# Will this change to a Trainium2 kernel pass its check?

The kernel runs 3 model parts in a row (pythia410, gru, glmedge) on the 8 cores of one Trainium2 chip. It is written with Tile and Bass and kept as a source tree under src/, which a build step joins into one file. The check builds it, runs it in the instruction-level simulator with the race detector on, and compares the outputs with a reference. The source before the change passes.

## The change

~~~diff
--- a/src/common/arena.py
+++ b/src/common/arena.py
@@ -13,6 +13,8 @@
                 raise ValueError(f"{name} and {other} share bytes in one phase")
         self.regions.append((name, at, at + size, life))
         return self.nc.alloc_sbuf_tensor_at(name, [P, *shape[1:]] if shape[0] == P else list(shape), dtype, offset=self.base + at)
+    def at(self, name):
+        return next(lo for other, lo, _, _ in self.regions if other == name)
     def table(self, prefix, rows, at, life=(0, 9)):
         out = {}
         for name, shape, dtype, *own in rows:
--- a/src/glmedge/loads.py
+++ b/src/glmedge/loads.py
@@ -5,14 +5,16 @@
     m.cs_in = [stream.load(m.csb[r:64:2, a:a + 1], i[k].rearrange("o n -> n o"), m.cs_clear)
                for a, k in enumerate(("cos", "sin")) for r in range(2)]
 def keys(m, stream, i, q):
-    src = i["k_past"].rearrange("b o (j s) e -> s (b o) j e", s=P)[:, 4 * q:4 * q + 4]
+    src = i["k_past"].rearrange("b o (s j) e -> s (b o) j e", s=P)[:, 4 * q:4 * q + 4]
     m.kc_in[q] = stream.load(m.kc[:, q % 2], src, m.kc_free[q % 2])
 def values(m, stream, i):
-    src = i["v_past"].rearrange("b o (j s) e -> s (b o) j e", s=P)
+    src = i["v_past"].rearrange("b o (s j) e -> s (b o) j e", s=P)
     m.vc_in = [stream.load(m.vc[:, 12 * a:12 * a + 12], src[:, 12 * a:12 * a + 12]) for a in range(2)]
-def weights(m, stream, i, *free):
-    w = {k: i[k].rearrange("(k p) c -> p k c", p=P) for k in ("w_q", "w_k", "w_v", "w_o")}
-    m.wkv_in = [stream.load(m.wkv[:, :, 0:P], w["w_k"], *free), stream.load(m.wkv[:, :, P:2 * P], w["w_v"])]
-    m.wq_in = [stream.load(m.wq[:, 8 * a:8 * a + 8, :], w["w_q"][:, 8 * a:8 * a + 8, :]) for a in range(2)]
-    m.wo_in = stream.load(m.wo[:], w["w_o"])
+def kv_weights(m, stream, i):
+    m.wkv_in = [stream.load(m.wkv[:, :, a * P:(a + 1) * P], i[k].rearrange("(k p) c -> p k c", p=P)) for a, k in enumerate(("w_k", "w_v"))]
+def q_weights(m, stream, i, *free):
+    src = i["w_q"].rearrange("(k p) c -> p k c", p=P)
+    m.wq_in = [stream.load(m.wq[:, 8 * a:8 * a + 8, :], src[:, 8 * a:8 * a + 8, :], *free) for a in range(2)]
+def out_weights(m, stream, i, *free):
+    m.wo_in = stream.load(m.wo[:], i["w_o"].rearrange("(k p) c -> p k c", p=P), *free)
 
--- a/src/glmedge/plan.py
+++ b/src/glmedge/plan.py
@@ -3,19 +3,18 @@
 from src.glmedge.config import B, G, KT
 BG = B * G
 def early():
-    return [("kT", (P, B, 2, P), BF16), ("vc", (P, B, 2, P), BF16), ("kc", (P, 2, 4, 2, P), BF16), ("csb", (P, 2), BF16),
+    return [("wkv", (P, KT, 256), BF16), ("kT", (P, B, 2, P), BF16), ("vc", (P, B, 2, P), BF16), ("kc", (P, 2, 4, 2, P), BF16), ("csb", (P, 2), BF16),
             ("csf", (P, 2), F32), ("swap", (P, 64, 2), BF16), ("rt", (P, P), BF16), ("sel", (BG, B), BF16), ("one", (P, 1), F32), ("ident32", (P, P), F32),
             ("yg", (P, CORES, 48), BF16), ("y", (P, CORES, B), BF16), ("sqy", (P, CORES, B), BF16), ("h", (P, KT, B), BF16),
-            ("rs", (P, 4, B), F32), ("qkv", (P, 6, B), BF16), ("qT", (P, B, G), BF16), ("kn", (P, B), BF16), ("vn", (B, P), BF16),
+            ("rs", (P, 3, B), F32), ("qkv", (P, 6, B), BF16), ("qT", (P, B, G), BF16), ("kn", (P, B), BF16), ("vn", (B, P), BF16),
             ("pr", (P, B, G), F32), ("sT", (P, 2, BG), F32), ("mx", (BG, 2), F32), ("p", (BG, 257), F32), ("den", (BG, 2), F32),
             ("pb", (BG, 257), BF16), ("pn", (BG, B), BF16), ("pT", (P, 2, BG), BF16), ("pnT", (B, BG), BF16),
             ("mixb", (P, G, B), BF16), ("mixg", (P, CORES, BG), BF16), ("y2T", (P, 2, 48), BF16), ("y2b", (48, 256), BF16)]
-def late():
-    return [("wq", (P, KT, 512), BF16), ("wkv", (P, KT, 256), BF16), ("wo", (P, KT, 256), BF16)]
-def place(arena, at, late_at):
+def place(arena, at):
     t, end = arena.table("e", early(), at)
-    u, _ = arena.table("e", late(), late_at, (5, 9))
-    m = SimpleNamespace(**t, **u)
+    t["wq"] = arena.place("e_wq", (P, KT, 512), BF16, arena.at("p_wqkv"), (4, 9))
+    t["wo"] = arena.place("e_wo", (P, KT, 256), BF16, arena.at("p_wup"), (5, 9))
+    m = SimpleNamespace(**t)
     m.kc_in, m.kc_free = {}, [None] * 2
     return m, end
 
--- a/src/glmedge/project.py
+++ b/src/glmedge/project.py
@@ -16,7 +16,7 @@
     pe.wait(a)
     a = pe.mark(chain(pe, bank.f32(B), [(k.avg[:], m.sqy[:, i, :]) for i in range(CORES)]))
     dve.wait(a)
-    read, m.rs_in = rsqrt(dve, m.rs[:, 3, :], bank.f32(B), EPS, [m.rs[:, i, :] for i in range(3)])
+    read, m.rs_in = rsqrt(dve, m.rs[:, 2, :], bank.f32(B), EPS, [m.rs[:, i, :] for i in range(3)])
     bank.free = (read,)
     yield
 def project(L, m, ring):
@@ -30,7 +30,7 @@
         yield
     a = pe.mark(ins)
     dve.wait(a, m.rs_in)
-    m.qkv_in = dve.mark(dve.eng.tensor_tensor(m.qkv[:], out, m.rs[:, 3, :].unsqueeze(1).to_broadcast([P, 6, B]), op=ALU.mult))
+    m.qkv_in = dve.mark(dve.eng.tensor_tensor(m.qkv[:], out, m.rs[:, 2, :].unsqueeze(1).to_broadcast([P, 6, B]), op=ALU.mult))
     bank.free = (m.qkv_in,)
     yield
 def rotate(L, m, k, ring):
--- a/src/gru/mlp.py
+++ b/src/gru/mlp.py
@@ -32,10 +32,10 @@
     b = pe.mark(chain(pe, bank.f32(n), [(k.avg[:], m.sq[:, i, 0:n]) for i in range(KT)]))
     yield
     dve.wait(b)
-    read, r = rsqrt(dve, m.rs[:, 3, 0:n], bank.f32(n), EPS, [m.rs[:, i, 0:n] for i in range(3)])
+    read, r = rsqrt(dve, m.rs[:, 2, 0:n], bank.f32(n), EPS, [m.rs[:, i, 0:n] for i in range(3)])
     bank.free = (read,)
     dve.wait(r)
-    m.norm_in = dve.mark(dve.eng.tensor_tensor(sq, c, m.rs[:, 3, 0:n].unsqueeze(1).to_broadcast([P, KT, n]), op=ALU.mult))
+    m.norm_in = dve.mark(dve.eng.tensor_tensor(sq, c, m.rs[:, 2, 0:n].unsqueeze(1).to_broadcast([P, KT, n]), op=ALU.mult))
     yield
 def widen(L, m, ring, X, s0, s1):
     pe, act, n = L.pe, L.act, (s1 - s0) * B
--- a/src/gru/plan.py
+++ b/src/gru/plan.py
@@ -7,7 +7,7 @@
             ("wdn", (P, 2 * KT, P), BF16), ("brow", (1, 3, P), BF16), ("h0", (B, 9, P), BF16), ("hT", (P, STEPS + 1, KT, B), BF16),
             ("th", (P, 2 * B), F32), ("mine", (P, 2, B), BF16), *gates, ("bup", (P, 2), F32),
             ("x1", (P, STEPS * B), F32), ("x1b", (P, P), BF16), ("xa", (P, KT, P), BF16), ("cc", (P, KT, P), BF16),
-            ("sq", (P, KT, P), BF16), ("rs", (P, 4, P), F32), ("hid", (P, 2, P), BF16), ("hg", (P, CORES, 2, P), BF16),
+            ("sq", (P, KT, P), BF16), ("rs", (P, 3, P), F32), ("hid", (P, 2, P), BF16), ("hg", (P, CORES, 2, P), BF16),
             ("y1b", (P, P), BF16), ("rows", (P, P), BF16)]
 def place(arena, at):
     t, end = arena.table("g", table(), at)
--- a/src/main.py
+++ b/src/main.py
@@ -29,10 +29,9 @@
         A = Arena(nc, base)
         fixed, at = A.table("k", consts.table() + vector_table(), 0)
         w.k = SimpleNamespace(**fixed)
-        front = at
         w.p, _, at = p_plan.place(A, at)
         w.g, at = g_plan.place(A, at)
-        w.e, at = e_plan.place(A, at, front)
+        w.e, at = e_plan.place(A, at)
         print("arena end", at, "of", SIZE)
         banks = all_banks(nc, stack)
         w.ring, w.g.banks = Ring(banks[0:6]), banks[6:8]
--- a/src/pythia410/ln.py
+++ b/src/pythia410/ln.py
@@ -1,7 +1,7 @@
 from src.common.names import ALU, BF16, P
 from src.common.norms import rsqrt
 from src.common.pe import turn
-from src.pythia410.config import EPS, KT, XR
+from src.pythia410.config import EPS, KT, XR, D
 def ln(L, m, k, ring, c):
     pe, act, dve = L.pe, L.act, L.dve
     e = dve.eng
@@ -25,7 +25,7 @@
         pe.wait(a, k.ready)
         tx = bank.bf16(BF16, KT, P)
         for i in range(KT):
-            ins = turn(pe, tx[:, i, :], m.xh[:, j, i * P:(i + 1) * P], k.ident)
+            ins = turn(pe, tx[:, i, :], m.xh[:, j, i:D:KT], k.ident)
         m.xh_free[j] = b = pe.mark(ins)
         act.wait(b, m.xT_free[c % 2])
         m.xT_in[t] = act.mark(act.eng.copy(m.xT[:, c % 2, :, j * P:(j + 1) * P], tx))
--- a/src/pythia410/loads.py
+++ b/src/pythia410/loads.py
@@ -1,20 +1,20 @@
 from src.common.names import P, bass
 from src.pythia410.config import NT, XR
-def vectors(v, stream, i):
-    for name in ("g_a", "b_a", "g_m", "b_m", "b_up", "b_o", "b_down"):
-        v.load(stream, "p_" + name, i[name][:])
+def vectors(m, stream, i):
+    cols = (("g_a", 0, 8), ("b_a", 8, 8), ("g_m", 16, 8), ("b_m", 24, 8), ("b_up", 32, 4), ("b_o", 36, 1), ("b_down", 37, 1))
+    m.vec_in = [stream.load(m.vecb[:, at:at + n], i[name].rearrange("(p k) -> p k", p=P)) for name, at, n in cols]
 def small(m, stream, i):
     for a, k in enumerate(("b_q", "b_k", "b_v")):
         m.brow_in = stream.load(m.brow[:, a, :], i[k].rearrange("(o p) -> o p", o=1))
         m.brow_ins = getattr(m, "brow_ins", []) + [m.brow_in]
-    m.cs_in = [stream.load(m.cs[:, a], i[k].rearrange("(t p) n -> p t n", p=P)) for a, k in enumerate(("cos", "sin"))]
+    m.csr_in = [stream.load(m.csr[:, a, :], i[k].rearrange("(t p) n -> t (p n)", p=P)) for a, k in enumerate(("cos", "sin"))]
 def x_tile(m, stream, i, t):
     m.x_in[t] = stream.load(m.xin[:, t % XR, :], i["x"][t * P:(t + 1) * P, :], m.x_free.get(t - XR))
 def qkv_weights(m, stream, i):
-    m.wqkv_in = [stream.load(m.wqkv[:, :, a * P:(a + 1) * P], i[k].rearrange("(k p) c -> p k c", p=P)) for a, k in enumerate(("w_q", "w_k", "w_v"))]
+    m.wqkv_in = [stream.load(m.wqkv[:, :, a * P:(a + 1) * P], i[k].rearrange("(p k) c -> p k c", p=P)) for a, k in enumerate(("w_q", "w_k", "w_v"))]
 def up_weights(m, stream, i):
-    m.wup_in = [stream.load(m.wup[:, 4 * a:4 * a + 4, :], i["w_up"].rearrange("(k p) c -> p k c", p=P)[:, 4 * a:4 * a + 4, :]) for a in range(2)]
+    m.wup_in = [stream.load(m.wup[:, 4 * a:4 * a + 4, :], i["w_up"].rearrange("(p k) c -> p k c", p=P)[:, 4 * a:4 * a + 4, :]) for a in range(2)]
 def down_weights(m, stream, i, pid):
-    m.wdn_in = [stream.load(m.wo[:], i["w_o"][:, :]), stream.load(m.wdn[:], i["w_down"].rearrange("(k p) c -> p k c", p=P))]
+    m.wdn_in = [stream.load(m.wo[:], i["w_o"][:, :]), stream.load(m.wdn[:], i["w_down"].rearrange("(p k) c -> p k c", p=P))]
     m.xc_in = stream.load(m.xc[:], i["x"].rearrange("(t p) c -> p t c", p=P)[:, :, bass.ds(pid * P, P)])
 
--- a/src/pythia410/plan.py
+++ b/src/pythia410/plan.py
@@ -2,21 +2,22 @@
 from src.common.names import BF16, CORES, F32, P
 from src.pythia410.config import CH, D, KT, NT, T, XR
 def front():
-    return [("wqkv", (P, KT, 384), BF16), ("xin", (P, XR, D), BF16), ("xh", (P, 2, D), BF16), ("xT", (P, 2, KT, CH), BF16),
+    return [("wqkv", (P, KT, 384), BF16, (0, 3)), ("xin", (P, XR, D), BF16, (0, 3)), ("xh", (P, 2, D), BF16, (0, 3)), ("xT", (P, 2, KT, CH), BF16),
             ("wup", (P, KT, 512), BF16), ("xb", (P, 2, 2, CH), BF16), ("sq", (P, 2, 2, CH), BF16), ("tn", (P, 2, 2, CH), BF16)]
 def back():
     return [("bqkv", (P, 6, 64), F32), ("brow", (1, 3, P), BF16), ("bup", (P, 4), F32), ("bout", (P, 1), F32),
-            ("cs", (P, 2, NT, 8), BF16), ("st", (P, 2, 2, 6), F32), ("mv", (P, 2, 2), F32), ("rs", (P, 2), F32), ("sc", (P, 3, 2), F32),
+            ("vecb", (P, 38), BF16), ("vec", (P, 38), F32), ("cs", (P, 2, 8, NT), BF16), ("st", (P, 2, 2, 6), F32), ("mv", (P, 2, 2), F32), ("rs", (P, 2), F32), ("sc", (P, 3, 2), F32),
             ("fr", (P, 2, 4, 16), F32), ("m4", (P, 2, 4, 4, 8), F32), ("qb", (P, 2, 4, 64), BF16),
             ("wdn", (P, 4, D), BF16), ("wo", (P, D), BF16), ("qk", (66, 4, T), BF16), ("va", (P, NT, 2, 65), BF16),
             ("mx", (P, 2, 2, 4), F32), ("nm", (P, 2, 2), BF16), ("pT", (P, 4, NT, P), BF16), ("rc", (P, 2, 2), F32),
             ("mix", (P, 2, 2, 64), BF16), ("mixT", (P, 2, CH), BF16), ("hid", (P, 2, 4, CH), BF16),
-            ("part", (P, CORES, CH), BF16), ("recv", (P, CORES, CH), BF16), ("a4", (P, 4, CH), F32), ("a2", (P, 2, CH), F32),
+            ("part", (P, CORES, CH), BF16, (1, 5)), ("recv", (P, CORES, CH), BF16), ("a4", (P, 4, CH), F32), ("a2", (P, 2, CH), F32),
             ("xc", (P, NT, P), BF16), ("y0T", (P, CH), BF16), ("odd", (P, 4, P), BF16), ("rowsT", (P, 2, P), BF16),
             ("xg", (P, CORES, 512), BF16)]
 def place(arena, at):
     f, mid = arena.table("p", front(), at, (0, 4))
     b, end = arena.table("p", back(), mid, (0, 5))
+    b["csr"] = arena.place("p_csr", (NT, 2, 1024), BF16, at=arena.at("p_part"), life=(0, 0))
     m = SimpleNamespace(**f, **b)
     m.x_in, m.x_free, m.xh_free, m.xT_in, m.xT_free = {}, {}, [None] * 2, {}, [None] * 2
     m.qb_free, m.qk_in, m.v_in, m.nm_in, m.nm_free, m.pT_in, m.pT_free = [None] * 2, {}, {}, {}, [None] * 2, {}, [None] * 4
--- a/src/pythia410/prepare.py
+++ b/src/pythia410/prepare.py
@@ -1,6 +1,6 @@
 from src.common.names import ALU, BF16, P
-from src.common.pe import chain
-from src.pythia410.config import KT, T
+from src.common.pe import chain, turn
+from src.pythia410.config import KT, NT, T
 def constants(L, m, k):
     g = L.pool.eng
     a = L.pool.mark(g.memset(m.va[:, :, :, 64:65], 1.0))
@@ -9,33 +9,47 @@
     m.ones_in = L.pool.mark(g.affine_select(m.qk[64:66, 2:4, :], m.qk[64:66, 2:4, :], pattern=[[-1, 2], [0, T]],
                                             compare_op=ALU.is_equal, fill=0.0, base=0, channel_multiplier=1))
     L.pool.wait(m.ones_in)
-def qkv(L, m, v, k, ring):
+def angles(L, m, k, ring):
     pe, dve = L.pe, L.dve
     bank = ring.take(pe)
-    pe.wait(v.ready, *m.wqkv_in, *m.brow_ins)
+    pe.wait(k.ready, *m.csr_in)
+    out = bank.bf16(BF16, 16, NT)
+    for a in range(2):
+        for n in range(8):
+            ins = turn(pe, out[:, 8 * a + n, :], m.csr[:, a, n:1024:8], k.ident)
+    a = pe.mark(ins)
+    dve.wait(a)
+    m.cs_in = dve.mark(dve.eng.tensor_copy(m.cs[:].rearrange("p a n t -> p (a n) t"), out))
+    bank.free = (m.cs_in,)
+def qkv(L, m, k, ring):
+    pe, dve = L.pe, L.dve
+    dve.wait(*m.vec_in)
+    m.vec_ready = dve.mark(dve.eng.tensor_copy(m.vec[:], m.vecb[:]))
+    bank = ring.take(pe)
+    pe.wait(k.ready, *m.vec_in, *m.wqkv_in, *m.brow_ins)
     out = bank.f32(384)
-    chain(pe, out, [(v.bf16("p_b_a", j).to_broadcast([P, P]), m.wqkv[:, j, :]) for j in range(KT)], last=False)
+    chain(pe, out, [(m.vecb[:, 8 + j:9 + j].to_broadcast([P, P]), m.wqkv[:, j, :]) for j in range(KT)], last=False)
     a = pe.mark(chain(pe, out, [(k.ones[0:1, :], m.brow[:].rearrange("o a p -> o (a p)"))], first=False))
-    dve.wait(a)
+    dve.wait(a, m.vec_ready)
     for j in range(KT):
-        dve.eng.tensor_scalar(m.wqkv[:, j, :], m.wqkv[:, j, :], v.f32("p_g_a", j), None, op0=ALU.mult)
+        dve.eng.tensor_scalar(m.wqkv[:, j, :], m.wqkv[:, j, :], m.vec[:, j:j + 1], None, op0=ALU.mult)
     m.wqkv_ready = dve.mark(dve.eng.tensor_copy(m.bqkv[:].rearrange("p a e -> p (a e)"), out))
     bank.free = (m.wqkv_ready,)
-def up(L, m, v, ring):
+def up(L, m, ring):
     pe, dve = L.pe, L.dve
     bank = ring.take(pe)
-    pe.wait(v.ready, *m.wup_in)
+    pe.wait(*m.wup_in)
     out = bank.f32(4)
     for h in range(4):
-        ins = chain(pe, out[:, h:h + 1], [(m.wup[:, j, h * P:(h + 1) * P], v.bf16("p_b_m", j)) for j in range(KT)])
+        ins = chain(pe, out[:, h:h + 1], [(m.wup[:, j, h:512:4], m.vecb[:, 24 + j:25 + j]) for j in range(KT)])
     a = pe.mark(ins)
     dve.wait(a)
-    b = dve.mark(dve.eng.tensor_tensor(m.bup[:], out, v.f32("p_b_up", 0, 4), op=ALU.add))
-    dve.eng.tensor_tensor(m.bout[:], v.f32("p_b_o"), v.f32("p_b_down"), op=ALU.add)
+    b = dve.mark(dve.eng.tensor_tensor(m.bup[:], out, m.vec[:, 32:36], op=ALU.add))
+    dve.eng.tensor_tensor(m.bout[:], m.vec[:, 36:37], m.vec[:, 37:38], op=ALU.add)
     bank.free = (b,)
     dve.wait(b)
     dve.eng.tensor_scalar(m.bup[:], m.bup[:], 0.5, None, op0=ALU.mult)
     for j in range(KT):
-        ins = dve.eng.tensor_scalar(m.wup[:, j, :], m.wup[:, j, :], v.f32("p_g_m", j), None, op0=ALU.mult)
+        ins = dve.eng.tensor_scalar(m.wup[:, j, :], m.wup[:, j, :], m.vec[:, 16 + j:17 + j], None, op0=ALU.mult)
     m.wup_ready = dve.mark(ins)
 
--- a/src/pythia410/rope.py
+++ b/src/pythia410/rope.py
@@ -2,8 +2,8 @@
 def rope(pool, m, t, j, ready):
     g = pool.eng
     lo, hi = m.fr[:, j, :, 0:8], m.fr[:, j, :, 8:16]
-    cos, sin = (m.cs[:, a, t, :].unsqueeze(1).to_broadcast([P, 4, 8]) for a in (0, 1))
-    pool.wait(ready, *m.cs_in)
+    cos, sin = (m.cs[:, a, :, t].unsqueeze(1).to_broadcast([P, 4, 8]) for a in (0, 1))
+    pool.wait(ready, m.cs_in)
     for a, (u, w) in enumerate(((lo, cos), (hi, sin), (hi, cos), (lo, sin))):
         ins = g.tensor_tensor(m.m4[:, j, a], u, w, op=ALU.mult)
     x = pool.mark(ins)
--- a/src/pythia410/up.py
+++ b/src/pythia410/up.py
@@ -11,7 +11,7 @@
         pe.wait(m.xT_in[2 * c + 1], m.wup_ready)
         for a in range(2):
             h = 2 * hh + a
-            ins = chain(pe, s[:, a, :], [(m.wup[:, i, h * P:(h + 1) * P], m.xT[:, c % 2, i, :]) for i in range(KT)])
+            ins = chain(pe, s[:, a, :], [(m.wup[:, i, h:512:4], m.xT[:, c % 2, i, :]) for i in range(KT)])
             if a == 0:
                 yield
         done = pe.mark(ins)
--- a/src/schedule.py
+++ b/src/schedule.py
@@ -20,7 +20,7 @@
     L, S, Q, k, v, p, g, e = w.L, w.S, w.Q, w.k, w.v, w.p, w.g, w.e
     e_prepare.tables(L, e)
     prepare.constants(L, p, k)
-    loads.vectors(v, Q, w.pi)
+    loads.vectors(p, Q, w.pi)
     g_loads.vectors(v, Q, w.gi, w.pid)
     e_loads.vectors(v, Q, w.ei)
     loads.small(p, Q, w.pi)
@@ -33,9 +33,10 @@
     g_loads.recurrent(g, S, w.gi, w.pid)
     g_loads.mlp(g, S, w.gi)
     e_loads.values(e, S, w.ei)
+    prepare.qkv(L, p, k, w.ring)
+    prepare.angles(L, p, k, w.ring)
     v.turn(L, w.ring.take(L.pe), k.ident, k.ready)
-    prepare.qkv(L, p, v, k, w.ring)
-    prepare.up(L, p, v, w.ring)
+    prepare.up(L, p, w.ring)
     run(g_prepare.state(L, g, k, w.ring), g_prepare.mlp(L, g, v, w.ring), e_prepare.rotation(L, e, k))
 def front(w, c):
     L, p, ring = w.L, w.p, w.ring
@@ -82,7 +83,9 @@
         run(front(w, c), back(w, c), close(w, c))
     run(glm_keys(w))
     p = w.p
-    e_loads.weights(w.e, w.S, w.ei, p.xT_free[0], p.xT_free[1], p.wqkv_done, p.xh_free[0], p.xh_free[1], p.xb_free[0], p.xb_free[1])
+    e_loads.kv_weights(w.e, w.S, w.ei)
+    e_loads.q_weights(w.e, w.S, w.ei, p.wqkv_done, *p.xh_free)
+    e_loads.out_weights(w.e, w.S, w.ei, p.xT_free[0])
     for s in range(8):
         run(gru_step(w, s))
     for n in range(5):
~~~

## Review

The question for src/schedule.py is in what order each engine and stream receives its work.

~~~text
$ cat -n src/schedule.py | sed -n '1,80p'
1	from src.common.names import BF16, F32, P
2	from src.common.weave import run
3	from src.glmedge import attend as e_attend
4	from src.glmedge import loads as e_loads
5	from src.glmedge import prepare as e_prepare
6	from src.glmedge import project as e_project
7	from src.glmedge.output import output
8	from src.gru import loads as g_loads
9	from src.gru import mlp as g_mlp
10	from src.gru import prepare as g_prepare
11	from src.gru import steps
12	from src.gru.config import GROUPS
13	from src.pythia410 import attend, loads, prepare
14	from src.pythia410.down import down
15	from src.pythia410.ln import ln
16	from src.pythia410.qkv import qkv
17	from src.pythia410.total import total
18	from src.pythia410.up import up
19	def begin(w):
20	    L, S, Q, k, v, p, g, e = w.L, w.S, w.Q, w.k, w.v, w.p, w.g, w.e
21	    e_prepare.tables(L, e)
22	    prepare.constants(L, p, k)
23	    loads.vectors(v, Q, w.pi)
24	    g_loads.vectors(v, Q, w.gi, w.pid)
25	    e_loads.vectors(v, Q, w.ei)
26	    loads.small(p, Q, w.pi)
27	    e_loads.angles(e, Q, w.ei)
28	    for t in range(3):
29	        loads.x_tile(p, S, w.pi, t)
30	    loads.qkv_weights(p, S, w.pi)
31	    loads.up_weights(p, S, w.pi)
32	    loads.down_weights(p, S, w.pi, w.pid)
33	    g_loads.recurrent(g, S, w.gi, w.pid)
34	    g_loads.mlp(g, S, w.gi)
35	    e_loads.values(e, S, w.ei)
36	    v.turn(L, w.ring.take(L.pe), k.ident, k.ready)
37	    prepare.qkv(L, p, v, k, w.ring)
38	    prepare.up(L, p, v, w.ring)
39	    run(g_prepare.state(L, g, k, w.ring), g_prepare.mlp(L, g, v, w.ring), e_prepare.rotation(L, e, k))
40	def front(w, c):
41	    L, p, ring = w.L, w.p, w.ring
42	    for t in range(2 * c, min(2 * c + 2, 10)):
43	        if t not in p.x_in:
44	            loads.x_tile(p, w.S, w.pi, t)
45	    yield from ln(L, p, w.k, ring, c)
46	    yield from qkv(L, p, w.k, ring, c)
47	    yield from up(L, p, ring, c)
48	def back(w, c):
49	    L, p, ring = w.L, w.p, w.ring
50	    for f in (attend.peaks, attend.shift, attend.weights, attend.mix):
51	        for t in (2 * c, 2 * c + 1):
52	            yield from f(L, p, w.k, ring, t)
53	    yield from attend.turn_mix(L, p, w.k, ring, c)
54	    yield from down(L, p, ring, w.X, c)
55	def close(w, c):
56	    yield from total(w.L, w.p, w.k, w.ring, w.X, c, w.y0d)
57	def gru_step(w, s):
58	    yield from steps.drive(w.L, w.g, w.k, w.p.xg, w.p.xg_in, s)
59	    yield from steps.step(w.L, w.g, w.X, s)
60	def gru_rows(w, n):
61	    L, g, ring, (s0, s1) = w.L, w.g, w.ring, GROUPS[n]
62	    yield from g_mlp.project(L, g, w.v, ring, w.X, w.p.odd, s0, s1)
63	    yield from g_mlp.norm(L, g, w.k, ring, s0, s1)
64	    yield from g_mlp.widen(L, g, ring, w.X, s0, s1)
65	    yield from g_mlp.narrow(L, g, w.v, w.k, ring, w.X, w.y1d, w.e.yg[:], s0, s1)
66	def glm_keys(w):
67	    for q in range(6):
68	        e_loads.keys(w.e, w.S, w.ei, q)
69	        yield from e_prepare.keys(w.L, w.e, w.k, w.ring, q)
70	def glm(w):
71	    L, e, k, ring = w.L, w.e, w.k, w.ring
72	    yield from e_project.rms(L, e, w.v, k, ring, w.pid, w.g.yg_in)
73	    yield from e_project.project(L, e, ring)
74	    yield from e_project.rotate(L, e, k, ring)
75	    yield from e_attend.scores(L, e, k, ring)
76	    yield from e_attend.soft(L, e, k, ring)
77	    yield from e_attend.mix(L, e, ring, w.X)
78	    yield from output(L, e, k, ring, w.X, w.pid, w.y2d)
79	def everything(w):
80	    begin(w)
~~~

The question for src/common/arena.py is how the arena places a tile, how it checks shared bytes between lifetimes, and whether a four-element row with its own lifetime is supported by the table function.

~~~text
$ cat -n src/common/arena.py | sed -n '1,21p'
1	from math import prod
2	from src.common.names import BYTES, P
3	SIZE = 212800
4	class Arena:
5	    def __init__(self, nc, base):
6	        self.nc, self.base, self.regions = nc, base, []
7	    def place(self, name, shape, dtype, at, life):
8	        size = prod(shape[1:]) * BYTES[dtype]
9	        if at % 32 or at + size > SIZE:
10	            raise ValueError(f"{name}: bytes {at} to {at + size} of {SIZE}")
11	        for other, lo, hi, (first, last) in self.regions:
12	            if at < hi and lo < at + size and first <= life[1] and life[0] <= last:
13	                raise ValueError(f"{name} and {other} share bytes in one phase")
14	        self.regions.append((name, at, at + size, life))
15	        return self.nc.alloc_sbuf_tensor_at(name, [P, *shape[1:]] if shape[0] == P else list(shape), dtype, offset=self.base + at)
16	    def table(self, prefix, rows, at, life=(0, 9)):
17	        out = {}
18	        for name, shape, dtype, *own in rows:
19	            out[name] = self.place(f"{prefix}_{name}", shape, dtype, at, own[0] if own else life)
20	            at += -(-prod(shape[1:]) * BYTES[dtype] // 32) * 32
21	        return out, at
~~~

schedule.py line 36 turns vectors before prepare.qkv, and arena.py line 18 accepts a row with its own lifetime. Three hazards stand out so far: vectors of the first model left unloaded in a shared table, e_wq and e_wo laid over live tiles, and p_csr laid over p_part. How does vectors.py assign rows and count loads?

~~~text
$ cat -n src/common/vectors.py | sed -n '1,26p'
1	from src.common.names import BF16, F32, P
2	from src.common.pe import turn
3	ROWS = 80
4	def table():
5	    return [("rows", (P, P), BF16), ("col", (P, ROWS), F32), ("colb", (P, ROWS), BF16)]
6	class Vectors:
7	    def __init__(self, t):
8	        self.t, self.at, self.n, self.marks = t, {}, 0, []
9	    def load(self, stream, name, src):
10	        n = src.shape[0] // P
11	        self.marks.append(stream.load(self.t.rows[self.n:self.n + n, :], src.rearrange("(k p) -> k p", p=P)))
12	        self.at[name] = self.n
13	        self.n += n
14	    def turn(self, L, bank, ident, ready):
15	        pe, dve = L.pe, L.dve
16	        pe.wait(ready, *self.marks)
17	        out = bank.bf16(BF16, self.n)
18	        m = pe.mark(turn(pe, out, self.t.rows[0:self.n, :], ident))
19	        dve.wait(m)
20	        dve.mark(dve.eng.tensor_copy(self.t.col[:, 0:self.n], out))
21	        self.ready = dve.mark(dve.eng.tensor_copy(self.t.colb[:, 0:self.n], out))
22	        bank.free = (self.ready,)
23	    def f32(self, name, k=0, n=1):
24	        return self.t.col[:, self.at[name] + k:self.at[name] + k + n]
25	    def bf16(self, name, k=0, n=1):
26	        return self.t.colb[:, self.at[name] + k:self.at[name] + k + n]
~~~

vectors.py lines 9 to 13 assign rows in load order and line 18 turns the loaded rows alone, so leaving the first model's vectors out leaves no hole. The question is in up.py where xT_free is set and which reads of wup and xb stand behind it.

~~~text
$ cat -n src/pythia410/up.py | sed -n '1,36p'
1	from math import pi, sqrt
2	from src.common.names import ACT, ALU, P
3	from src.common.pe import chain
4	from src.pythia410.config import CH, KT
5	A = sqrt(2 / pi)
6	def up(L, m, ring, c):
7	    pe, act, dve = L.pe, L.act, L.dve
8	    for hh in range(2):
9	        bank = ring.take(pe)
10	        s = bank.f32(2, CH)
11	        pe.wait(m.xT_in[2 * c + 1], m.wup_ready)
12	        for a in range(2):
13	            h = 2 * hh + a
14	            ins = chain(pe, s[:, a, :], [(m.wup[:, i, h * P:(h + 1) * P], m.xT[:, c % 2, i, :]) for i in range(KT)])
15	            if a == 0:
16	                yield
17	        done = pe.mark(ins)
18	        if hh == 1:
19	            m.xT_free[c % 2] = done
20	        y, q, t = m.xb[:, hh], m.sq[:, hh], m.tn[:, hh]
21	        act.wait(done, m.xb_free[hh])
22	        for a in range(2):
23	            ins = act.eng.activation(y[:, a, :], s[:, a, :], ACT.Identity, bias=m.bup[:, 2 * hh + a:2 * hh + a + 1], scale=0.5)
24	        e = act.mark(ins)
25	        bank.free = (e,)
26	        dve.wait(e)
27	        x = dve.mark(dve.eng.tensor_tensor(q, y, y, op=ALU.mult))
28	        dve.wait(x)
29	        x = dve.mark(dve.eng.tensor_scalar(q, q, 8 * 0.044715 * A, 2 * A, op0=ALU.mult, op1=ALU.add))
30	        dve.wait(x)
31	        x = dve.mark(dve.eng.tensor_tensor(q, q, y, op=ALU.mult))
32	        act.wait(x)
33	        x = act.mark(act.eng.activation(t, q, ACT.Tanh))
34	        dve.wait(x, m.hid_free[c % 2])
35	        m.xb_free[hh] = m.hid_in[c] = dve.mark(dve.eng.scalar_tensor_tensor(m.hid[:, c % 2, 2 * hh:2 * hh + 2, :], t, 1.0, y, op0=ALU.add, op1=ALU.mult))
36	        yield
~~~

The question for src/pythia410/ln.py is which engines read xin and xh, and whether xh_free covers the last read of both.

~~~text
$ cat -n src/pythia410/ln.py | sed -n '1,33p'
1	from src.common.names import ALU, BF16, P
2	from src.common.norms import rsqrt
3	from src.common.pe import turn
4	from src.pythia410.config import EPS, KT, XR
5	def ln(L, m, k, ring, c):
6	    pe, act, dve = L.pe, L.act, L.dve
7	    e = dve.eng
8	    for j in range(2):
9	        x = m.xin[:, (2 * c + j) % XR, :]
10	        dve.wait(m.x_in[2 * c + j])
11	        e.bn_stats(m.st[:, j, 0, :], x[:, 0:512])
12	        a = dve.mark(e.bn_stats(m.st[:, j, 1, :], x[:, 512:1024]))
13	        dve.wait(a)
14	        a = dve.mark(e.bn_aggr(m.mv[:, j, :], m.st[:, j].rearrange("p a s -> p (a s)")))
15	        yield
16	    dve.wait(a)
17	    _, r = rsqrt(dve, m.rs[:], m.mv[:, :, 1], EPS, [m.sc[:, i, :] for i in range(3)])
18	    yield
19	    for j in range(2):
20	        t = 2 * c + j
21	        dve.wait(r, m.xh_free[j])
22	        a = dve.mark(e.tensor_scalar(m.xh[:, j, :], m.xin[:, t % XR, :], m.mv[:, j, 0:1], m.rs[:, j:j + 1], op0=ALU.subtract, op1=ALU.mult))
23	        m.x_free[t] = a
24	        bank = ring.take(pe)
25	        pe.wait(a, k.ready)
26	        tx = bank.bf16(BF16, KT, P)
27	        for i in range(KT):
28	            ins = turn(pe, tx[:, i, :], m.xh[:, j, i * P:(i + 1) * P], k.ident)
29	        m.xh_free[j] = b = pe.mark(ins)
30	        act.wait(b, m.xT_free[c % 2])
31	        m.xT_in[t] = act.mark(act.eng.copy(m.xT[:, c % 2, :, j * P:(j + 1) * P], tx))
32	        bank.free = (m.xT_in[t],)
33	        yield
~~~

The question is where src/pythia410/qkv.py marks wqkv_done, which reads of wqkv stand before it, and how the rotation is called from there.

~~~text
$ cat -n src/pythia410/qkv.py | sed -n '1,31p'
1	from src.common.names import ALU, BF16, P
2	from src.common.pe import chain, turn
3	from src.pythia410.config import KT
4	from src.pythia410.rope import rope
5	def qkv(L, m, k, ring, c):
6	    pe, act, dve = L.pe, L.act, L.dve
7	    add = dve.eng.tensor_tensor
8	    for j in range(2):
9	        t = 2 * c + j
10	        bank = ring.take(pe)
11	        pe.wait(m.xT_in[t], m.wqkv_ready)
12	        a = pe.mark(chain(pe, bank.f32(384), [(m.xT[:, c % 2, i, j * P:(j + 1) * P], m.wqkv[:, i, :]) for i in range(KT)]))
13	        m.wqkv_done = a
14	        s = bank.f32(6, 64)
15	        dve.wait(a, m.qb_free[j])
16	        r = dve.mark(add(m.fr[:, j], s[:, 0:4, 0:16], m.bqkv[:, 0:4, 0:16], op=ALU.add))
17	        q = dve.mark(add(m.qb[:, j, :, 16:64], s[:, 0:4, 16:64], m.bqkv[:, 0:4, 16:64], op=ALU.add))
18	        m.v_in[t] = dve.mark(add(m.va[:, t, :, 0:64], s[:, 4:6, :], m.bqkv[:, 4:6, :], op=ALU.add))
19	        bank.free = (m.v_in[t],)
20	        turned = rope(L.pool, m, t, j, r)
21	        yield
22	        bank = ring.take(pe)
23	        pe.wait(q, turned)
24	        tq = bank.bf16(BF16, 4, P)
25	        for i in range(4):
26	            ins = turn(pe, tq[0:64, i, :], m.qb[:, j, i, :], k.ident)
27	        m.qb_free[j] = b = pe.mark(ins)
28	        act.wait(b)
29	        m.qk_in[t] = act.mark(act.eng.copy(m.qk[0:64, :, t * P:(t + 1) * P], tq[0:64]))
30	        bank.free = (m.qk_in[t],)
31	        yield
~~~

up.py line 19, ln.py line 29 and qkv.py line 13 set the marks that are handed to the weight loads. The sizes in pythia410/plan.py are given by names. The question is what KT, XR, NT, CH, D and T are in src/pythia410/config.py.

~~~text
$ cat -n src/pythia410/config.py | sed -n '1,13p'
1	from src.common.names import ALL
2	T, D, KT = 1280, 1024, 8
3	NT = T // 128
4	CH = 256
5	CHUNKS = T // CH
6	EPS, SCALE = 1e-5, 0.125
7	XR = 3
8	N = "pythia410_"
9	def spec():
10	    cols = {N + k: (None, ALL) for k in ("w_q", "w_k", "w_v", "w_up")}
11	    rows = {N + k: (ALL, None) for k in ("w_o", "w_down")}
12	    vecs = {N + k: (ALL,) for k in ("b_q", "b_k", "b_v", "b_o", "b_up", "b_down")}
13	    return cols | rows | vecs
~~~

The sizes of the third model's tiles hang on its B, G and KT. The question is what src/glmedge/config.py holds for these, so that e_wq, e_wo and e_wkv can be sized against wqkv, xin, xh and wup.

~~~text
$ cat -n src/glmedge/config.py | sed -n '1,7p'
1	from src.common.names import ALL, QUADS
2	B, G, KT = 24, 4, 16
3	EPS, SCALE = 1e-6, 0.088388348
4	N = "glmedge_"
5	def spec():
6	    heads = {N + k: (None, QUADS) for k in ("w_q", "w_k", "w_v")}
7	    return heads | {N + k: ("hbm", QUADS, None, None) for k in ("k_past", "v_past")} | {N + "w_o": (None, ALL)}
~~~

The tile p_csr lies on the bytes of p_part. The question is which engine writes part first in src/pythia410/down.py, on which wait, and whether hid, wo and wdn are read in the order the change gives them.

~~~text
$ cat -n src/pythia410/down.py | sed -n '1,21p'
1	from src.common.names import CORES, P
2	from src.common.pe import chain
3	from src.pythia410.config import CH
4	def down(L, m, ring, X, c):
5	    pe, act, r = L.pe, L.act, c % 2
6	    for dd in range(CORES // 2):
7	        bank = ring.take(pe)
8	        s = bank.f32(2, CH)
9	        pe.wait(m.mixT_in[c], m.hid_in[c], *m.wdn_in)
10	        for a in range(2):
11	            cols = slice((2 * dd + a) * P, (2 * dd + a + 1) * P)
12	            ins = chain(pe, s[:, a, :], [(m.wo[:, cols], m.mixT[:, r, :])] + [(m.wdn[:, i, cols], m.hid[:, r, i, :]) for i in range(4)])
13	            if a == 0:
14	                yield
15	        b = pe.mark(ins)
16	        act.wait(b, m.part_sent)
17	        m.part_in[c] = act.mark(act.eng.copy(m.part[:, 2 * dd:2 * dd + 2, :], s))
18	        bank.free = (m.part_in[c],)
19	        yield
20	    m.mixT_free[r] = m.hid_free[r] = b
21	    m.recv_in[c], m.part_sent = X.part.swap(m.recv[:], m.part[:], "R p S t -> S p R t", m.part_in[c], m.xg_in.get(c - 1))
~~~

The arena end must be summed. From the plans, front is 38912, the new back 71936 and the new early 47328 bytes, 158176 of 212800. What do the tiles of src/gru/plan.py, with their 32-byte rounding, add to that?

~~~text
$ cat -n src/gru/plan.py | sed -n '1,17p'
1	from types import SimpleNamespace
2	from src.common.names import BF16, CORES, F32, P
3	from src.gru.config import B, KT, STEPS
4	def table():
5	    gates = [(k, (P, B), F32) for k in ("rb", "nt", "z", "u", "v", "w", "state")]
6	    return [("win", (P, KT, 3, P), BF16), ("wbk", (P, KT, 3, P), BF16), ("wo", (P, KT, P), BF16), ("wup", (P, KT, 2 * P), BF16),
7	            ("wdn", (P, 2 * KT, P), BF16), ("brow", (1, 3, P), BF16), ("h0", (B, 9, P), BF16), ("hT", (P, STEPS + 1, KT, B), BF16),
8	            ("th", (P, 2 * B), F32), ("mine", (P, 2, B), BF16), *gates, ("bup", (P, 2), F32),
9	            ("x1", (P, STEPS * B), F32), ("x1b", (P, P), BF16), ("xa", (P, KT, P), BF16), ("cc", (P, KT, P), BF16),
10	            ("sq", (P, KT, P), BF16), ("rs", (P, 4, P), F32), ("hid", (P, 2, P), BF16), ("hg", (P, CORES, 2, P), BF16),
11	            ("y1b", (P, P), BF16), ("rows", (P, P), BF16)]
12	def place(arena, at):
13	    t, end = arena.table("g", table(), at)
14	    m = SimpleNamespace(**t)
15	    m.bank_free, m.sent, m.state_in, m.th_free, m.h_in = [None] * 2, [None] * 2, None, None, {}
16	    m.x1b_sent = m.hid_sent = m.rows_sent = m.yg_sent = None
17	    return m, end
~~~

The second model's table needs its batch and step count. The question is what B, KT, STEPS and GROUPS are in src/gru/config.py.

~~~text
$ cat -n src/gru/config.py | sed -n '1,7p'
1	from src.common.names import ALL
2	STEPS, B, KT = 8, 64, 8
3	GROUPS = ((0, 1), (1, 3), (3, 5), (5, 7), (7, 8))
4	EPS = 1e-5
5	N = "gru_"
6	def spec():
7	    return {N + k: (None, ALL) for k in ("w_o", "w_mup", "w_mdown")} | {N + k: (ALL,) for k in ("b_o", "b_mup", "b_mdown")}
~~~

The constants lie at the start of the arena. The question is which tiles and sizes src/common/consts.py puts there, and in what type the identity is made.

~~~text
$ cat -n src/common/consts.py | sed -n '1,14p'
1	from src.common.names import ALU, BF16, FAR, P
2	def table():
3	    return [("ident", (P, P), BF16), ("ones", (P, P), BF16), ("avg", (P, P), BF16), ("mask", (P, 2, P), BF16)]
4	def make(L, k):
5	    pool = L.pool
6	    g = pool.eng
7	    marks = [pool.mark(g.memset(k.ident[:], 0.0)), pool.mark(g.memset(k.mask[:], 0.0))]
8	    g.memset(k.ones[:], 1.0)
9	    g.memset(k.avg[:], 1.0 / 1024)
10	    pool.wait(*marks)
11	    g.affine_select(k.ident[:], k.ident[:], pattern=[[-1, P]], compare_op=ALU.not_equal, fill=1.0, base=0, channel_multiplier=1)
12	    for a, s in ((0, 1), (1, -1)):
13	        ins = g.affine_select(k.mask[:, a, :], k.mask[:, a, :], pattern=[[-s, P]], compare_op=ALU.is_ge, fill=FAR, base=0, channel_multiplier=s)
14	    return pool.mark(ins)
~~~

gru sums to 52512 and constants with vectors to 2016, so 158176+52512+2016=212704 of 212800 fits. Strided columns as PE operands remain; this stays open, likely harmless. Does the changed kernel pass the check?

## Verdict

1. The change permutes the first model's contraction rows, loads its vectors directly, moves wkv to own bytes, keeps e_wq and e_wo over the older tiles they already covered, and lays p_csr over p_part.
2. Space: 38912+71936+47328 for p and e, 52512 for gru, 2016 for constants and vectors give 212704 of 212800.
3. e_wq, 16*512*2=16384, covers exactly wqkv 6144, xin 6144, xh 4096. qkv.py line 13 marks the last wqkv read; ln.py lines 22 to 29 carry the xin read through PE into xh_free. Both slots' marks are handed to the load.
4. e_wo, 8192, covers exactly wup. Chunk 4 is even, so xT_free[0] (up.py lines 17 to 19) follows the last wup read. The dropped xb waits guard no shared byte.
5. p_csr and p_part are 4096 each. The PE turns in angles precede the PE mark that down.py line 16 awaits before writing part.
6. vectors.py lines 9 to 13 number rows by loading.
7. Layouts agree: xh columns i:D:8 with "(p k)" weights, and hidden 4p+h with wdn.
8. Open: a limit on strided PE operands, the weightiest remaining risk; likely allowed. It comes out as a pass.

Forecast: passes.

## The check

~~~text
tile_stack_pythia410_gru_glmedge.py: 37 modules, 1156 lines
Relative error of output 0 in the simulator: 3.758e-03
Relative error of output 1 in the simulator: 5.037e-03
Relative error of output 2 in the simulator: 6.010e-03
1 passed
~~~

## What the pass rests on

The kernel passed, and the strided operands raised nothing. Marks on one engine's semaphore are dropped once a higher count was seen, so kc_free waits may already cover q_weights. What does src/pythia410/total.py wait for before its transfers?

~~~text
$ cat -n src/pythia410/total.py | sed -n '1,38p'
1	from src.common.names import ALU, BF16, P
2	from src.common.pe import turn
3	from src.pythia410.config import CH
4	def total(L, m, k, ring, X, c, y0d):
5	    pe, act, dve = L.pe, L.act, L.dve
6	    add, e = ALU.add, dve.eng
7	    bank = ring.take(pe)
8	    xT = bank.bf16(BF16, CH)
9	    pe.wait(m.xc_in)
10	    for j in range(2):
11	        ins = turn(pe, xT[:, j * P:(j + 1) * P], m.xc[:, 2 * c + j, :], k.ident)
12	    x = pe.mark(ins)
13	    dve.wait(m.recv_in[c])
14	    a = dve.mark(e.tensor_tensor(m.a4[:], m.recv[:, 0:4, :], m.recv[:, 4:8, :], op=add))
15	    dve.wait(a)
16	    a = dve.mark(e.tensor_tensor(m.a2[:], m.a4[:, 0:2, :], m.a4[:, 2:4, :], op=add))
17	    dve.wait(a)
18	    a = dve.mark(e.scalar_tensor_tensor(m.a4[:, 0, :], m.a2[:, 0, :], m.bout[:], m.a2[:, 1, :], op0=add, op1=add))
19	    dve.wait(a, x, m.y_sent)
20	    y = dve.mark(e.tensor_tensor(m.y0T[:], m.a4[:, 0, :], xT, op=add))
21	    bank.free = (y,)
22	    yield
23	    if c < 4:
24	        dve.wait(y)
25	        o = dve.mark(e.tensor_copy(m.odd[:, c, :], m.y0T[:, 1:CH:2]))
26	        m.xg_in[c], m.odd_sent = X.odd.gather(m.xg[:, :, c * P:(c + 1) * P], m.odd[:, c, :], "R p t -> S p R t", o)
27	    bank = ring.take(pe)
28	    pe.wait(y)
29	    out = bank.bf16(BF16, 2, P)
30	    for j in range(2):
31	        ins = turn(pe, out[:, j, :], m.y0T[:, j * P:(j + 1) * P], k.ident)
32	    m.y_sent = b = pe.mark(ins)
33	    act.wait(b, m.rows_sent)
34	    r = act.mark(act.eng.copy(m.rowsT[:], out))
35	    bank.free = (r,)
36	    yield
37	    dst = y0d[2 * c * P:(2 * c + 2) * P, :].rearrange("(j p) (r c) -> p j r c", p=P, c=P)
38	    m.rows_in[c], m.rows_sent = X.rows.gather(dst, m.rowsT[:], "R p j c -> S p j R c", r)
~~~

A transfer on the sp lane between the last x tile and the weight loads could order them as well. The question is which lane src/common/exchange.py uses for swap, gather and settle, and which waits it puts there.

~~~text
$ cat -n src/common/exchange.py | sed -n '1,20p'
1	class Channel:
2	    def __init__(self, tc, lanes, name, depth=2):
3	        self.pool, self.depth, self.k = lanes.pool, depth, 0
4	        self.arrive = [tc.alloc_semaphore(f"{name}_arrive{i}") for i in range(depth)]
5	        self.sent = [tc.alloc_semaphore(f"{name}_sent{i}") for i in range(depth)]
6	    def gather(self, dst, src, pattern, *after):
7	        return self._send(dst, src, dict(repeat=pattern), after)
8	    def swap(self, dst, src, pattern, *after):
9	        return self._send(dst, src, dict(rearrange=pattern), after)
10	    def _send(self, dst, src, how, after):
11	        g, (turn, i) = self.pool.eng, divmod(self.k, self.depth)
12	        self.k += 1
13	        self.pool.wait(*after)
14	        ins = g.remote_dma_broadcast_einops(dst, src, remote_sem=self.arrive[i], local_sem=self.sent[i], **how)
15	        return (self.arrive[i], 16 * (turn + 1)), (self.sent[i], g.remote_dma_broadcast_local_sem_inc * (turn + 1))
16	    def settle(self, lane):
17	        inc = self.pool.eng.remote_dma_broadcast_local_sem_inc
18	        for i in range(min(self.k, self.depth)):
19	            turns = (self.k - i - 1) // self.depth + 1
20	            lane.wait((self.sent[i], inc * turns), (self.arrive[i], 16 * turns))
~~~

The sp lane must be known in full before one order is taken away. The question is which lines of src use L.sp, nc.sync or a dma_start outside stream.py, and through them could hold the weight loads back.

~~~text
$ grep -rnE 'L\.sp|\bsp\b|nc\.sync|dma_start' src
src/main.py:40:            w.S, w.Q = Stream(tc, L.sp, "w", 12), Stream(tc, L.act, "v", 8)
src/main.py:48:            nc.sync.dma_start(out=o[:, :], in_=d[:, :])
src/common/stream.py:11:        self.lane.eng.dma_start(out=dst, in_=src).then_inc(self.sems[i], 16)
src/common/lanes.py:16:        for k, eng in (("pe", nc.tensor), ("act", nc.scalar), ("dve", nc.vector), ("pool", nc.gpsimd), ("sp", nc.sync)):
~~~

total.py line 38 and exchange.py lines 11 to 14 send from the pool lane, and the grep shows the sp lane issuing transfers through Stream, plus main.py line 48 at the end. So no exchange transfer on the sp lane orders the weights after x tile 9. What happens when the wq loads lose both marks and the keys ahead of them?

The order guards the e_wq bytes: its two halves together lie over p_wqkv, p_xin and p_xh, whose last reads come in chunk 4. It is held by the kc_free marks that glm_keys puts earlier on the sp lane, which count PE work behind chunk 4; wqkv_done and xh_free are lower counts of the same semaphore, so they are dropped there. The patch takes that order away by issuing wq ahead of glm_keys without marks. The lane then waits at most for x_free of tile 6 and older loads, and wq should overwrite bytes that chunk 4, perhaps chunk 3, still reads.

~~~diff
--- a/src/schedule.py
+++ b/src/schedule.py
@@ -81,10 +81,10 @@
     begin(w)
     for c in range(5):
         run(front(w, c), back(w, c), close(w, c))
+    e_loads.q_weights(w.e, w.S, w.ei)
     run(glm_keys(w))
     p = w.p
     e_loads.kv_weights(w.e, w.S, w.ei)
-    e_loads.q_weights(w.e, w.S, w.ei, p.wqkv_done, *p.xh_free)
     e_loads.out_weights(w.e, w.S, w.ei, p.xT_free[0])
     for s in range(8):
         run(gru_step(w, s))
~~~

The build should succeed and the run should stop: likely a read of p_wqkv, p_xin or p_xh is reported as potentially conflicting with e_wq, or the race detector names a RaceCondition on those bytes first.

~~~text
tile_stack_pythia410_gru_glmedge.py: 37 modules, 1156 lines
E   concourse.bass_interp.WorkerRaceCondition: Worker process crashed during simulation: 1 (exit code 1), 2 (exit code 1), 3 (exit code 1), 4 (exit code 1), 5 (exit code 1), 6 (exit code 1), 7 (exit code 1)
E   Worker 1 raised bass_rust.RaceCondition: Single-core race (core 0)
E   WRITE(timed_kernel/e_wq_212) without proper synchronization with prior op READ(timed_kernel/p_wqkv_108) which is PE instruction #584, but this WRITE is only synchronized with PE instructions through #565. The current op is SDMA packets on HWDGE queue of SP (qSPDynamicHW) engines 0,1,2,3,4,5,6,7,8,9,10,11,12,13,14,15 (#34 on engine 0).
E   Prior Instruction I-1643 :  PE Matmult wait:S[lane_act]>=62 out=[dt.float32@bank1_set:[[512, 128], [1, 384]]] in=[dt.bfloat16@timed_kernel/p_wqkv_108_set:[[3072, 128], [1, 384]], dt.bfloat16@timed_kernel/p_xT_111_set+2048:[[4096, 128], [1, 128]]] start_tensor_calc=True stop_tensor_calc=False tile_size=(128, 128) tile_position=(0, 0)  layer=timed_kernel
E   Current Instruction I-2443 :  SP DMACopy wait:S[w10]>=32 out=[dt.bfloat16@timed_kernel/e_wq_212_set:[[8192, 128], [512, 8], [1, 512]]] in=[dt.bfloat16@glmedge_w_q_set:[[512, 128], [65536, 8], [1, 512]]] queue=qSPDynamicHW mode=Copy oob_is_err=True cce_op=AluOpType.bypass single_packet=False ant_dge_precooked=True  update:S[w10]+=16 layer=timed_kernel
E   Prior READ AP: PhysicalAccessPattern(ap=[[3072, 128], [1, 384]], offset=0, dtype=dt.bfloat16, dynamic_ap_info=None, memref='timed_kernel/p_wqkv_108', memsetref='timed_kernel/p_wqkv_108_set', shape_register=None, bass_ap=None)
E   Current WRITE AP: PhysicalAccessPattern(ap=[[8192, 128], [512, 8], [1, 512]], offset=0, dtype=dt.bfloat16, dynamic_ap_info=None, memref='timed_kernel/e_wq_212', memsetref='timed_kernel/e_wq_212_set', shape_register=None, bass_ap=None)
E   Shadow view of prior READ:47
E   Shadow view of current WRITE:846
E   Prior Instruction Traceback:
E     File "test_sim_stack_pythia410_gru_glmedge.py", line 1161, in test_tile_stack_pythia410_gru_glmedge
E       _rtest()
E     File "test_sim_stack_pythia410_gru_glmedge.py", line 867, in test_tile_stack_pythia410_gru_glmedge
E       _ret = tile_stack_pythia410_gru_glmedge_kernel(tc, ins, outs)
E     File "src/main.py:44, in tile_stack_pythia410_gru_glmedge_kernel
E       schedule__everything(w)
E     File "src/schedule.py:83, in schedule__everything
E       common_weave__run(schedule__front(w, c), schedule__back(w, c), schedule__close(w, c))
E     File "src/common/weave.py:3, in common_weave__run
E       for _ in s:
E     File "src/schedule.py:47, in schedule__front
E       yield from pythia410_qkv__qkv(L, p, w.k, ring, c)
E     File "src/pythia410/qkv.py:12, in pythia410_qkv__qkv
E       a = pe.mark(common_pe__chain(pe, bank.f32(384), [(m.xT[:, c % 2, i, j * common_names__P:(j + 1) * common_names__P], m.wqkv[:, i, :]) for i in range(pythia410_config__KT)]))
E     File "src/common/pe.py:3, in common_pe__chain
E       ins = pe.eng.matmul(out, w, x, start=(first and i == 0), stop=(last and i == len(pairs) - 1))
E   Current Instruction Traceback:
E     File "test_sim_stack_pythia410_gru_glmedge.py", line 1161, in test_tile_stack_pythia410_gru_glmedge
E       _rtest()
E     File "test_sim_stack_pythia410_gru_glmedge.py", line 867, in test_tile_stack_pythia410_gru_glmedge
E       _ret = tile_stack_pythia410_gru_glmedge_kernel(tc, ins, outs)
E     File "src/main.py:44, in tile_stack_pythia410_gru_glmedge_kernel
E       schedule__everything(w)
E     File "src/schedule.py:84, in schedule__everything
E       glmedge_loads__q_weights(w.e, w.S, w.ei)
E     File "src/glmedge/loads.py:17, in glmedge_loads__q_weights
E       m.wq_in = [stream.load(m.wq[:, 8 * a:8 * a + 8, :], src[:, 8 * a:8 * a + 8, :], *free) for a in range(2)]
E     File "src/common/stream.py:11, in load
E       self.lane.eng.dma_start(out=dst, in_=src).then_inc(self.sems[i], 16)
E   caused by RuntimeError: in instruction I-2443: OpDebugInfo(OpDebugInfoData { op_name: None, tensorizer_id: None, filename: Some("tile_stack_pythia410_gru_glmedge.py"), lineno: Some(116), bass_funcname: Some("common_stream__Stream.load"), kernel_name: Some("test_tile_stack_pythia410_gru_glmedge:timed_kernel"), 
E   (The other workers' errors are in this exception's `raised`, and on stderr.)
1 failed
~~~

## Why

In src/glmedge/plan.py, e_wq starts at p_wqkv and its 16384 bytes cover p_wqkv, p_xin and p_xh. In the kernel that passed, src/schedule.py issues q_weights on the sp lane after glm_keys, whose loads are handed kc_free, and hands it wqkv_done and xh_free. The try that issued q_weights before glm_keys and without marks ended in a RaceCondition: the write of e_wq was synchronized with PE instructions through #565, while the prior read of p_wqkv was #584. Place and marks were taken away together, so the runs do not isolate which of them holds; no run took an order away from e_wo or p_csr. In these runs, the e_wq load held when issued behind glm_keys with its marks and raced when issued ahead of glm_keys without them.

Read before the verdict: src/schedule.py:1-80, src/common/arena.py:1-21, src/common/vectors.py:1-26, src/pythia410/up.py:1-36, src/pythia410/ln.py:1-33, src/pythia410/qkv.py:1-31, src/pythia410/config.py:1-13, src/glmedge/config.py:1-7, src/pythia410/down.py:1-21, src/gru/plan.py:1-17, src/gru/config.py:1-7, src/common/consts.py:1-14.
